# Will this change to a Trainium2 kernel pass its check?

The kernel runs 3 model parts in a row (llama1b, internvit, internlm) on the 8 cores of one Trainium2 chip. It is written with Tile and Bass and kept as a source tree under src/, which a build step joins into one file. The check builds it, runs it in the instruction-level simulator with the race detector on, and compares the outputs with a reference. The source before the change passes.

## The change

~~~diff
--- a/src/common/stream.py
+++ b/src/common/stream.py
@@ -15,12 +15,12 @@
             self.n += 1
             e.sp.wait(*marks)
             if self.n > SHARING or s not in self.gates:
-                self.gates[s] = e.gate(f"load{self.n}", [self.tensors[s]])
+                self.gates[s] = e.gate(f"load{self.n:02d}", [self.tensors[s]])
             gate = self.gates[s]
             how = {} if key[0] == "x" or key in ("w_q", "w_kv", "w_o") else dict(max_dma_last_dim=2048)
             for i, (out, src) in enumerate(parts(self.tensors[s])):
                 if i and key == "w_q":
-                    gate = e.gate(f"load{self.n}b", [self.tensors[s]])
+                    gate = e.gate(f"load{self.n:02d}b", [self.tensors[s]])
                 e.nc.sync.dma_start(out=out, in_=src, **how).then_inc(gate.sem, 16)
                 self.mark[key] = self.mark[key, i] = gate.raise_by(16)
             self.slot_of[key] = s
--- a/src/internvit/down.py
+++ b/src/internvit/down.py
@@ -6,7 +6,7 @@
     a = e.arena
     w, part = view(e.stream.tensor("w2_down"), [4, 1024]), a.partM[:, SLOT[u], :]
     e.pe.wait(e.at["fold", 1], e.at["gelu", min(u, 1)])
-    free = [e.at["r5", "sent"], e.at["r6", "sent"]] if u else [e.at["2values", 4]]
+    free = [e.at["r4", "sent"], e.at["r5", "sent"]] if u else [e.at["2values", 4]]
     for q in range(2):
         cols = slice(512 * q, 512 * q + 512)
         pairs = [(a.hid2[:, j, 128 * u : 128 * u + 128], w[:, j, cols]) for j in range(4)]
--- a/src/internvit/middle.py
+++ b/src/internvit/middle.py
@@ -8,7 +8,7 @@
     nc, a, act = e.nc, e.arena, e.act
     rw, ready, banks = ROWS[i], [], [e.banks.next(e.pe) for _ in range(2)]
     cols = [slice(512 * q, 512 * q + 512) for q in range(2)]
-    e.pe.wait(e.at["bias row"], e.at["bias rows"])
+    e.pe.wait(e.at["bias row"], e.at["bias rows"], e.at["y0 right", 0])
     flip = lambda q: i == 0 and q == 1
     pieces = lambda q: [(u + 1, a.recv2[:, u, cols[q]], e.at[name, "got"]) for u, name in PIECES[i]]
     marks = rows.gather(e, *((b, flip(q), pieces(q), (a.biased, a.y0[:, cols[q]])) for q, b in enumerate(banks)))
--- a/src/llama/tail.py
+++ b/src/llama/tail.py
@@ -3,9 +3,9 @@
 from src.common.matmul import share
 from src.common.names import OP
 from src.llama.middle import ROWS
-PIECE_SLOT = (0, 1, 2, 3, 0, 1, 0)
-PIECE_SENT = ("l0", "l0", "l1", "l1", "r0", "r0", "r4")
-PIECE_SEND = ("r0", "r0", "r2", "r2", "r4", "r5", "r6")
+PIECE_SLOT = (0, 1, 2, 3, 2, 0, 1)
+PIECE_SENT = ("l0", "l0", "l1", "l1", "r2", "r0", "r0")
+PIECE_SEND = ("r0", "r0", "r2", "r2", "r4", "r5", "r5")
 LEFT_SENDS = ((0, 2), (2, 4), (4, 5))
 def down(e, t, q, dst, free=()):
     e.pe.wait(e.at["product", 7 if t < 3 else 15])
@@ -40,7 +40,8 @@
 def right(e, n):
     i, q = divmod(n, 2)
     dst = e.arena.partL[:, PIECE_SLOT[i], 512 * q : 512 * q + 512]
-    e.at["right", i, q] = down(e, max(i - 1, 0), 2 * min(i, 1) + q, dst, [e.at[PIECE_SENT[i], "sent"]])
+    free = [e.at[PIECE_SENT[i], "sent"], e.at["2values", 4] if i == 4 else None]
+    e.at["right", i, q] = down(e, max(i - 1, 0), 2 * min(i, 1) + q, dst, free)
 def send_right(e, lo, hi):
     a, s = e.arena, PIECE_SLOT[lo]
     after = [e.at["right", hi - 1, q] for q in range(2)] + [e.at["l1", "got"]]
--- a/src/orders.py
+++ b/src/orders.py
@@ -5,6 +5,7 @@
 HAND_OVER = "L1 L2 L3 L4 L5 a0 n0 R0 p0 r2 a1 n1 r3 r4 p1"
 LAYER2 = """
     r5 Q0 R3 b0 Q1 v0 S0 D0 S1 M0 S2 D1 T0 M1 D2 S3 T1 D3 S4 M2 D4 V0 M3 T2 V1 T3 X0 V2 M4 W0 X1 V3 T4 X2 W1 X3 V4 W2 X4
-    W3 W4 r8 N0 r9 r10 P0 r11 N1 r12 P1 U0 Y0 Y1 G0 r13 b1 U1 Z0 y0 U2 z0 U3 Y2 b2 G1 G2 G3 G4"""
-LAYER3 = "K0 Z1 b3 K1 Z2 b4 J0 J1 O0 O1 b5"
+    W3 W4 Y0 Y1 r8 N0 r9 r10 P0 b1 r11 N1 r12 P1 U0 G0 r13 U1 Z0 y0 U2 z0 U3 Y2 G1 G2 G3 G4 b2"""
+LAYER3 = "K0 Z1 b3 K1 Z2 b4"
+LAST = "J0 J1 O0 O1 b5"
 
--- a/src/schedule.py
+++ b/src/schedule.py
@@ -19,22 +19,25 @@
     consts.fill(e)
     rotary.load(e, 2)
     return loads[FIRST_LOADS:]
+def in_flight(*parts):
+    return [way + part for way in ("got_", "own_", "sent_") for part in parts]
 def run(tc, ins, outs):
     e = Env(tc, ins, outs)
     nc = tc.nc
     e.y = rank0.buffers(nc, BF)
     queues = {mybir.EngineType.SP, mybir.EngineType.Activation}
     with tc.manual_schedule(engines=queues):
-        with section(e, "layer1", ["load30", "load31"]):
+        with section(e, "main", ["load3", *in_flight("y0c", "y1a", "y1b")]):
             held = start(e)
             pid = nc.sync.partition_id()
             steps.run_early(e, orders.ATTENTION1 + " " + orders.HIDDEN, pid, held)
-        with section(e, "layer2", ["got_m", "sent_m1", "sent_m3", "got_h4", "load"]):
             steps.run_late(e, orders.HAND_OVER)
             steps.run_late(e, orders.LAYER2)
+            steps.run_late(e, orders.LAYER3)
         rank0.store(e, nc.sync, pid, 0)
-        with section(e, "layer3", [a + b for a in ("got_", "own_", "sent_") for b in ("y1b", "y2")]):
-            steps.run_late(e, orders.LAYER3)
         rank0.store(e, nc.sync, pid, 1)
-        rank0.store(e, nc.scalar, nc.scalar.partition_id(), 2)
+        act_pid = nc.scalar.partition_id()
+        with section(e, "last", in_flight("y2")):
+            steps.run_late(e, orders.LAST)
+        rank0.store(e, nc.scalar, act_pid, 2)
 
--- a/src/steps.py
+++ b/src/steps.py
@@ -57,7 +57,7 @@
 SENDS = {
     "L2": lambda e: tail.send_left(e, 0), "L4": lambda e: tail.send_left(e, 1), "L5": lambda e: tail.send_left(e, 2),
     "r3": lambda e: tail.send_right(e, 0, 2), "r7": lambda e: tail.send_right(e, 2, 4), "r9": lambda e: tail.send_right(e, 4, 5),
-    "r11": lambda e: tail.send_right(e, 5, 6), "r13": lambda e: tail.send_right(e, 6, 7),
+    "r13": lambda e: tail.send_right(e, 5, 7),
     "W0": lambda e: iv_attention.send(e, 0, 1), "W2": lambda e: iv_attention.send(e, 1, 3), "W4": lambda e: iv_attention.send(e, 3, 5),
     "G0": lambda e: iv_down.send(e, 0, 1), "G2": lambda e: iv_down.send(e, 1, 3), "G4": lambda e: iv_down.send(e, 3, 5),
 }
@@ -77,9 +77,10 @@
         e.stream.release("w2_qkvo", e.at["2part", 4, "pe"], e.at["h31", "got"])
     elif step == "r13":
         e.stream.release(("w_down", 0), e.at["down"])
+        e.stream.release(("w_down", 2), e.at["down"])
         e.exchange.credit("hid free", [e.arena.h4T[:], e.arena.recv4[:]], [e.at["down"]])
     elif step == "z0":
-        for j in (2, 4, 6):
+        for j in (4, 6):
             e.stream.release(("w_down", j), e.at["down"], e.at["h4", "got"])
     elif step == "Y2":
         lm_down.clear(e)
~~~

## Review

The change merges sections, moves orders, renumbers partL slots and swaps down's waits. This look opens src/schedule.py: how are sections opened, and what does the name list given to section hold?

~~~text
$ cat -n src/schedule.py | sed -n '1,60p'
1	from concourse import mybir
2	from src import orders, steps
3	from src.common import consts, rank0, vectors, warm
4	from src.common.env import Env
5	from src.common.names import BF
6	from src.common.sections import section
7	from src.internlm import plan as lm_plan
8	from src.internvit import plan as iv_plan
9	from src.llama import plan, rotary
10	FIRST_LOADS = 13
11	def start(e):
12	    loads = [*plan.loads(e.ins), *iv_plan.loads(e.ins), *lm_plan.loads(e.ins)]
13	    e.stream.want(*loads[:FIRST_LOADS])
14	    vectors.load_gains(e, ["llama1b_g_a"], e.nc.scalar)
15	    warm.start(e, 12)
16	    rotary.load(e, 0)
17	    e.nc.scalar.preload_act_table_set(steps.EXP)
18	    rotary.load(e, 1)
19	    consts.fill(e)
20	    rotary.load(e, 2)
21	    return loads[FIRST_LOADS:]
22	def run(tc, ins, outs):
23	    e = Env(tc, ins, outs)
24	    nc = tc.nc
25	    e.y = rank0.buffers(nc, BF)
26	    queues = {mybir.EngineType.SP, mybir.EngineType.Activation}
27	    with tc.manual_schedule(engines=queues):
28	        with section(e, "layer1", ["load30", "load31"]):
29	            held = start(e)
30	            pid = nc.sync.partition_id()
31	            steps.run_early(e, orders.ATTENTION1 + " " + orders.HIDDEN, pid, held)
32	        with section(e, "layer2", ["got_m", "sent_m1", "sent_m3", "got_h4", "load"]):
33	            steps.run_late(e, orders.HAND_OVER)
34	            steps.run_late(e, orders.LAYER2)
35	        rank0.store(e, nc.sync, pid, 0)
36	        with section(e, "layer3", [a + b for a in ("got_", "own_", "sent_") for b in ("y1b", "y2")]):
37	            steps.run_late(e, orders.LAYER3)
38	        rank0.store(e, nc.sync, pid, 1)
39	        rank0.store(e, nc.scalar, nc.scalar.partition_id(), 2)
~~~

Lines 28 to 39 of src/schedule.py open three sections with name lists; what a list does was not in those lines. This look opens src/common/sections.py: how are names matched, and what happens to gates when a section closes?

~~~text
$ cat -n src/common/sections.py | sed -n '1,80p'
1	from contextlib import contextmanager
2	from src.common.lanes import Gate
3	@contextmanager
4	def section(e, name, in_flight=()):
5	    before = {lane.name: lane.count for lane in e.lanes}
6	    e.gates.clear()
7	    e.stream.touched.clear()
8	    e.arena.touched.clear()
9	    done = {}
10	    with e.tc.tile_critical(name=name, done=done):
11	        yield
12	        on_its_own = [g for g in e.gates if g.name.startswith(tuple(in_flight))]
13	        for g in e.gates:
14	            if g in on_its_own:
15	                done[g.sem, g.count] = [t[:] for t in g.tensors]
16	            elif all(lane.seen.get(g.sem.num, 0) < g.count for lane in e.lanes):
17	                e.sp.wait((g.sem, g.count))
18	        placed = [t[:] for t in e.arena.touched.values()]
19	        wide = [*placed, e.banks.tensor[:], *(e.stream.tensors[s][:] for s in sorted(e.stream.touched))]
20	        for lane in e.lanes:
21	            if lane is e.pool or lane is e.sp:
22	                waited = [g for g in e.gates if g not in on_its_own and lane.seen.get(g.sem.num, 0) >= g.count]
23	                covered = {t.name: t for g in waited for t in g.tensors}
24	                tensors = [t[:] for t in covered.values()]
25	            else:
26	                tensors = wide
27	            if lane.count > before[lane.name]:
28	                lane.settle()
29	            elif lane is not e.sp:
30	                continue
31	            end = Gate(e.tc, f"{name}_{lane.name}", tensors)
32	            lane.eng.sem_inc(end.sem, 1)
33	            done[end.raise_by(1)] = end.tensors
~~~

Lines 9 to 33 of sections.py show that names are prefixes: a gate with a listed prefix goes into done, another gate is waited for by SP unless a lane saw its count. The partL slots are renumbered in src/llama/tail.py. This look opens that file: who writes, sends and reads each partL slot, and which waits stand before each write?

~~~text
$ cat -n src/llama/tail.py | sed -n '1,80p'
1	from src.common import rows
2	from src.common.stream import view
3	from src.common.matmul import share
4	from src.common.names import OP
5	from src.llama.middle import ROWS
6	PIECE_SLOT = (0, 1, 2, 3, 0, 1, 0)
7	PIECE_SENT = ("l0", "l0", "l1", "l1", "r0", "r0", "r4")
8	PIECE_SEND = ("r0", "r0", "r2", "r2", "r4", "r5", "r6")
9	LEFT_SENDS = ((0, 2), (2, 4), (4, 5))
10	def down(e, t, q, dst, free=()):
11	    e.pe.wait(e.at["product", 7 if t < 3 else 15])
12	    pairs = []
13	    for j in range(8):
14	        key = ("w_down", j - j % 2)
15	        w = view(e.stream.tensor(key), [2, 2048])[:, j % 2, 512 * q : 512 * q + 512]
16	        pairs.append((e.arena.hid[:, j, 128 * t : 128 * t + 128], w, e.stream.mark[key]))
17	    e.at["down"], done = share(e, pairs, dst, (e.act, e.dve)[q % 2], free)
18	    return done
19	def left(e, t):
20	    for q in range(2):
21	        e.at["left", t, q] = down(e, t, q, e.arena.partL[:, t - 1, 512 * q : 512 * q + 512])
22	def send_left(e, i):
23	    a, (lo, hi) = e.arena, LEFT_SENDS[i]
24	    e.exchange.send(f"l{i}", a.recvL[:, lo:hi, :], a.partL[:, lo:hi, :], [a.recvL, a.partL], [e.at["left", hi, q] for q in range(2)], **rows.BY_ROWS)
25	def clear(e):
26	    e.pool.wait(e.at["columns", 1])
27	    for lo in (32, 96):
28	        e.pool.settle()
29	        e.at["y0 clear"] = e.pool.mark(e.nc.gpsimd.memset(e.arena.y0[lo : lo + 32, 0:1024], 0.0))
30	    e.pool.settle()
31	def sum_left(e, half):
32	    nc, a, dve, rw = e.nc, e.arena, e.dve, ROWS[half]
33	    dve.wait(e.at["y0 clear"])
34	    banks, cols = [e.banks.next(e.pe) for _ in range(2)], [slice(512 * q, 512 * q + 512) for q in range(2)]
35	    pieces = lambda q: [(t, a.recvL[:, t - 1, cols[q]], e.at[f"l{(t - 1) // 2}", "got"]) for t in ((1, 2), (3, 4, 5))[half]]
36	    marks = rows.gather(e, *((b, q, pieces(q)) for q, b in enumerate(banks)))
37	    for q, b in enumerate(banks):
38	        dve.wait(marks[q])
39	        b.free = e.at["y0", half, q] = dve.mark(nc.vector.tensor_tensor(out=a.y0[rw, cols[q]], in0=b.f[rows.home(rw, q), :], in1=a.x1[rw, cols[q]], op=OP.add))
40	def right(e, n):
41	    i, q = divmod(n, 2)
42	    dst = e.arena.partL[:, PIECE_SLOT[i], 512 * q : 512 * q + 512]
43	    e.at["right", i, q] = down(e, max(i - 1, 0), 2 * min(i, 1) + q, dst, [e.at[PIECE_SENT[i], "sent"]])
44	def send_right(e, lo, hi):
45	    a, s = e.arena, PIECE_SLOT[lo]
46	    after = [e.at["right", hi - 1, q] for q in range(2)] + [e.at["l1", "got"]]
47	    e.exchange.send(f"r{lo}", a.recvR[:, lo:hi, :], a.partL[:, s : s + hi - lo, :], [a.recvR, a.partL], after, **rows.BY_ROWS)
48	def sum_right(e, i):
49	    nc, a, dve = e.nc, e.arena, e.dve
50	    rw, side = (slice(0, 16), *ROWS)[i], min(i, 1)
51	    piece = lambda t, q: (t, a.recvR[:, t + side, 512 * q : 512 * q + 512], e.at[PIECE_SEND[t + side], "got"])
52	    banks = [e.banks.next(e.pe) for _ in range(2)]
53	    marks = rows.gather(e, *((b, q, [piece(t, q) for t in ((0,), (0, 1, 2), (3, 4, 5))[i]]) for q, b in enumerate(banks)))
54	    dve.wait(*e.at["normed2", 0], *e.at["normed2", 1])
55	    for q, b in enumerate(banks):
56	        out = slice(1024 * side + 512 * q, 1024 * side + 512 * q + 512)
57	        dve.wait(marks[q])
58	        b.free = e.at["y0 right", i] = dve.mark(nc.vector.tensor_tensor(out=a.y0[rw, out], in0=b.f[rows.home(rw, q), :], in1=a.x1[rw, out], op=OP.add))
~~~

Hazards to settle: partL and partM bytes shared with other tiles, the free marks in down.py, gates that a prefix now selects or drops, and y0 and partial-sum lifetimes. This look searches src/ for the partial-sum and receive tiles: which bytes do partL, partM, recvR, recv4, hid2 and h4T take, and who touches them?

~~~text
$ grep -rnE 'partL|partM|recvR|recv4|hid2|h4T|h3Tb|part2' src
src/llama/tail.py:21:        e.at["left", t, q] = down(e, t, q, e.arena.partL[:, t - 1, 512 * q : 512 * q + 512])
src/llama/tail.py:24:    e.exchange.send(f"l{i}", a.recvL[:, lo:hi, :], a.partL[:, lo:hi, :], [a.recvL, a.partL], [e.at["left", hi, q] for q in range(2)], **rows.BY_ROWS)
src/llama/tail.py:42:    dst = e.arena.partL[:, PIECE_SLOT[i], 512 * q : 512 * q + 512]
src/llama/tail.py:47:    e.exchange.send(f"r{lo}", a.recvR[:, lo:hi, :], a.partL[:, s : s + hi - lo, :], [a.recvR, a.partL], after, **rows.BY_ROWS)
src/llama/tail.py:51:    piece = lambda t, q: (t, a.recvR[:, t + side, 512 * q : 512 * q + 512], e.at[PIECE_SEND[t + side], "got"])
src/internvit/down.py:7:    w, part = view(e.stream.tensor("w2_down"), [4, 1024]), a.partM[:, SLOT[u], :]
src/internvit/down.py:12:        pairs = [(a.hid2[:, j, 128 * u : 128 * u + 128], w[:, j, cols]) for j in range(4)]
src/internvit/down.py:20:    e.exchange.send(f"m{lo}", recv[:, at : at + hi - lo, :], a.partM[:, s : s + hi - lo, :], [recv, a.partM], after, **BY_ROWS)
src/internvit/up.py:10:    dst = a.hid2[:, j, 128 * rest : 128 * rest + 8 * per].rearrange("p (u r i) -> p r u i", r=8, i=16)
src/internvit/up.py:25:    pairs = lambda j, ks: [(w[:, k, 128 * j : 128 * j + 128], a.h3Tb[:, :, 64 * k : 64 * k + 64]) for k in ks]
src/internvit/attention.py:18:    mix.output(e, C, u, wo, e.arena.part2[:, u, :], [e.at["fold", 0]])
src/internvit/attention.py:22:    e.exchange.send(f"o2{lo}", a.recv2[:, lo:hi, :], a.part2[:, lo:hi, :], [a.recv2, a.part2], after, **BY_ROWS)
src/internvit/middle.py:23:    dst, src = (a.h3Tb, a.hs3b) if i else (a.h3Ta, a.hs3a)
src/internvit/middle.py:25:    spreading.run(e, ["h31a", "h31"] if i else ["h30"], ROWS[i], e.at["normed3", i], "internvit_g_m", "internvit_b_m", takes, dst, src, [e.at["part2 free"]] if i else [])
src/internlm/down.py:16:    e.exchange.send(f"d4{side}", a.recv4[:, side : side + 1, :], src, [a.recv4, a.part4], marks, **BY_ROWS)
src/internlm/tail.py:7:    piece = lambda q: [(1, a.recv4[:, side, cols[q]], e.at[f"d4{side}", "got"])]
src/internlm/front.py:20:    e.exchange.send("h4", a.h4T[:], a.hs4[:].rearrange("p k n -> p (k n)"), [a.h4T, a.hs4], [last, e.at["hid free"]], repeat="R p f -> S p R f")
src/internlm/up.py:11:            pairs = [(view(e.stream.tensor(("w3", c, k // 4)), [4, 1024])[:, k % 4, at : at + 128], a.h4T[:, 0:N, 16 * k : 16 * k + 16], e.stream.mark["w3", c, k // 4]) for k in range(16)]
src/common/places.py:52:    "partL": (TOP + 61984, [128, 5, 1024], BF),
src/common/places.py:54:    "recvR": (TOP + 22048, [128, 7, 1024], BF),
src/common/places.py:65:    "part2": (TOP + 36384, [128, 5, 1024], BF),
src/common/places.py:69:    "h3Tb": (TOP + 36384, [128, 8, 512], BF),
src/common/places.py:70:    "hid2": (TOP + 82464, [128, 4, 640], BF),
src/common/places.py:72:    "partM": (TOP + 61984, [128, 5, 1024], BF),
src/common/places.py:74:    "h4T": (TOP + 49696, [128, 8, 256], BF),
src/common/places.py:75:    "recv4": (TOP + 53792, [128, 2, 1024], BF),
src/steps.py:75:        e.exchange.credit("part2 free", [e.arena.h3Tb[:]], [e.at[o, "sent"] for o in ("o20", "o21", "o23")])
src/steps.py:80:        e.exchange.credit("hid free", [e.arena.h4T[:], e.arena.recv4[:]], [e.at["down"]])
~~~

The grep shows partL and partM both at TOP + 61984 with shape 128 by 5 by 1024 in places.py lines 52 and 72. This look opens src/common/places.py: which other tiles share bytes with them?

~~~text
$ cat -n src/common/places.py | sed -n '1,80p'
1	from math import prod
2	from src.common.names import BF, F32
3	SLOT, SLOTS = 8192, 12
4	TOP = SLOT * SLOTS
5	LATE = (TOP + 96448, TOP + 104640)
6	PLAN = {
7	    "ident": (TOP, [128, 128], BF),
8	    "mask": (TOP + 256, [128, 128], BF),
9	    "pick": (TOP + 512, [128, 208], BF),
10	    "cols": (TOP + 928, [128, 8], F32),
11	    "gains": (TOP + 960, [128, 80], BF),
12	    "z": (TOP + 1312, [128, 2, 4, 65], BF),
13	    "small": (TOP + 2368, [128, 48], F32),
14	    "eps": (TOP + 2560, [128, 1], F32),
15	    "small2": (TOP + 112832, [128, 64], F32),
16	    "biased": (TOP + 113088, [128, 128], BF),
17	    "bias49": (TOP + 113344, [128, 32], BF),
18	    "x1": (TOP + 2592, [128, 2048], F32),
19	    "own": (TOP + 10784, [128, 2048], BF),
20	    "y0": (TOP + 10784, [128, 2048], BF),
21	    "xn": (TOP + 14880, [128, 2048], BF),
22	    "junk": (TOP + 14880, [128, 2048], BF),
23	    "xn2": (TOP + 14880, [128, 1024], BF),
24	    "brow": (TOP + 16928, [33, 1024], BF),
25	    "hs": (TOP + 18976, [128, 2, 16, 48], BF),
26	    "vecrows": (TOP + 18976, [128, 128], BF),
27	    "hs2a": (TOP + 18976, [128, 8, 32], BF),
28	    "hs2b": (TOP + 19488, [128, 8, 48], BF),
29	    "hs3a": (TOP + 20256, [128, 8, 16], BF),
30	    "hs3b": (TOP + 20512, [128, 8, 64], BF),
31	    "hs4": (TOP + 21536, [128, 16, 16], BF),
32	    "blank": (TOP + 22048, [128, 512], BF),
33	    "hTA": (TOP + 22048, [128, 8, 768], BF),
34	    "silu": (TOP + 34336, [128, 2, 384], F32),
35	    "pT": (TOP + 37408, [128, 2, 6, 4, 128], BF),
36	    "part": (TOP + 49696, [128, 3, 2048], BF),
37	    "recvA": (TOP + 61984, [128, 3, 2048], BF),
38	    "recvB": (TOP + 74272, [128, 3, 2048], BF),
39	    "xT": (TOP + 86560, [128, 2, 16, 128], BF),
40	    "qT": (TOP + 94752, [128, 4, 768], BF),
41	    "kT": (TOP + 100896, [128, 1, 768], BF),
42	    "v": (TOP + 102432, [128, 6, 1, 65], BF),
43	    "qk": (TOP + 103232, [128, 2, 5, 64], F32),
44	    "rot_a": (TOP + 105792, [128, 5, 64], F32),
45	    "rot_b": (TOP + 107072, [128, 5, 64], F32),
46	    "turned": (TOP + 108352, [128, 2, 5, 64], BF),
47	    "trig": (TOP + 109632, [128, 3, 6, 32], BF),
48	    "mix": (TOP + 110784, [128, 2, 4, 64], BF),
49	    "mixT": (TOP + 111808, [128, 2, 2, 128], BF),
50	    "hTB": (TOP + 37408, [128, 8, 768], BF),
51	    "hid": (TOP + 49696, [128, 8, 768], BF),
52	    "partL": (TOP + 61984, [128, 5, 1024], BF),
53	    "recvL": (TOP + 72224, [128, 5, 1024], BF),
54	    "recvR": (TOP + 22048, [128, 7, 1024], BF),
55	    "flat": (TOP + 91680, [128, 1024], BF),
56	    "h2Ta": (TOP + 36384, [128, 8, 256], BF),
57	    "h2Tb": (TOP + 40480, [128, 8, 384], BF),
58	    "v2": (TOP + 46624, [128, 5, 2, 65], BF),
59	    "v2T": (TOP + 47936, [128, 640], BF),
60	    "mix2": (TOP + 47936, [128, 2, 2, 64], BF),
61	    "mix2T": (TOP + 48448, [128, 2, 1, 128], BF),
62	    "q2T": (TOP + 82464, [128, 2, 640], BF),
63	    "k2T": (TOP + 85024, [128, 2, 640], BF),
64	    "p2T": (TOP + 66080, [128, 2, 5, 2, 128], BF),
65	    "part2": (TOP + 36384, [128, 5, 1024], BF),
66	    "recv2": (TOP + 72224, [128, 5, 1024], BF),
67	    "x1b": (TOP + 87584, [128, 1024], F32),
68	    "h3Ta": (TOP + 93728, [128, 8, 128], BF),
69	    "h3Tb": (TOP + 36384, [128, 8, 512], BF),
70	    "hid2": (TOP + 82464, [128, 4, 640], BF),
71	    "recvM": (TOP + 46624, [128, 1, 1024], BF),
72	    "partM": (TOP + 61984, [128, 5, 1024], BF),
73	    "y1": (TOP + 91680, [128, 1024], BF),
74	    "h4T": (TOP + 49696, [128, 8, 256], BF),
75	    "recv4": (TOP + 53792, [128, 2, 1024], BF),
76	    "part4": (TOP + 57888, [128, 2048], BF),
77	    "hid3T": (TOP + 22048, [128, 8, 128], BF),
78	    "silu3": (TOP + 24096, [128, 2, 384], F32),
79	    "y2": (TOP + 2592, [128, 2048], BF),
80	}
~~~

This look opens src/internvit/down.py: which partM slot does each unit write, and what does each send read?

~~~text
$ cat -n src/internvit/down.py | sed -n '1,20p'
1	from src.common.stream import view
2	from src.common.matmul import share
3	from src.common.rows import BY_ROWS
4	SLOT = (4, 0, 1, 2, 3)
5	def run(e, u):
6	    a = e.arena
7	    w, part = view(e.stream.tensor("w2_down"), [4, 1024]), a.partM[:, SLOT[u], :]
8	    e.pe.wait(e.at["fold", 1], e.at["gelu", min(u, 1)])
9	    free = [e.at["r5", "sent"], e.at["r6", "sent"]] if u else [e.at["2values", 4]]
10	    for q in range(2):
11	        cols = slice(512 * q, 512 * q + 512)
12	        pairs = [(a.hid2[:, j, 128 * u : 128 * u + 128], w[:, j, cols]) for j in range(4)]
13	        m, e.at["down2", u, q] = share(e, pairs, part[:, cols], (e.act, e.dve)[q], free)
14	    if u == 4:
15	        e.stream.release("w2_down", m)
16	def send(e, lo, hi):
17	    a, s = e.arena, SLOT[lo]
18	    recv, at = (a.recv2, lo) if lo else (a.recvM, 0)
19	    after = [e.at["down2", hi - 1, q] for q in range(2)] + [e.at["h31", "got"] if lo else None]
20	    e.exchange.send(f"m{lo}", recv[:, at : at + hi - lo, :], a.partM[:, s : s + hi - lo, :], [recv, a.partM], after, **BY_ROWS)
~~~

This look opens src/common/matmul.py: how does share use the free list?

~~~text
$ cat -n src/common/matmul.py | sed -n '1,22p'
1	from src.common.names import AF
2	def chain(e, out, pairs, start=True, stop=True):
3	    last = len(pairs) - 1
4	    for i, (lhsT, rhs, *marks) in enumerate(pairs):
5	        e.pe.wait(*marks)
6	        ins = e.nc.tensor.matmul(out=out, lhsT=lhsT, rhs=rhs, start=start and i == 0, stop=stop and i == last)
7	    return e.pe.mark(ins)
8	def share(e, pairs, dst, lane, free=()):
9	    rows = dst.shape[0]
10	    b = e.banks.next(e.pe)
11	    done = chain(e, b.f[0:rows, 0 : dst.shape[1]], pairs)
12	    lane.wait(done, *free)
13	    b.free = lane.mark(lane.copy(dst, b.f[0:rows, 0 : dst.shape[1]]))
14	    return done, b.free
15	def product(e, gate, up, silu, out, view, free_silu=(), free_out=()):
16	    nc, act, dve = e.nc, e.act, e.dve
17	    (bg, mg), (bu, mu) = gate, up
18	    act.wait(mg, *free_silu)
19	    bg.free = act.mark(nc.scalar.activation(out=silu, in_=bg.f[:, 0:384], func=AF.Silu))
20	    dve.wait(mu, bg.free, *free_out)
21	    bu.free = dve.mark(nc.vector.tensor_mul(out=out, in0=view(bu.f[:, 0:384]), in1=view(silu)))
22	    return bu.free
~~~

places.py shows p2T over partL slots 2 to 4 (66080 lies 4096 after 61984), and down.py line 4 has partM slots 4, 0, 1, 2, 3. This look opens src/internvit/middle.py: what does the second norm read of y0 and biased?

~~~text
$ cat -n src/internvit/middle.py | sed -n '1,25p'
1	from src.common import rows
2	from src.common.names import AF
3	from src.common.norm import layer_norm
4	from src.internvit import spread as spreading
5	ROWS = (slice(0, 32), slice(0, 112))
6	PIECES = ([(0, "o20")], [(0, "o20"), (1, "o21"), (2, "o21"), (3, "o23"), (4, "o23")])
7	def norm(e, i):
8	    nc, a, act = e.nc, e.arena, e.act
9	    rw, ready, banks = ROWS[i], [], [e.banks.next(e.pe) for _ in range(2)]
10	    cols = [slice(512 * q, 512 * q + 512) for q in range(2)]
11	    e.pe.wait(e.at["bias row"], e.at["bias rows"])
12	    flip = lambda q: i == 0 and q == 1
13	    pieces = lambda q: [(u + 1, a.recv2[:, u, cols[q]], e.at[name, "got"]) for u, name in PIECES[i]]
14	    marks = rows.gather(e, *((b, flip(q), pieces(q), (a.biased, a.y0[:, cols[q]])) for q, b in enumerate(banks)))
15	    for q, b in enumerate(banks):
16	        act.wait(marks[q])
17	        b.free = act.mark(nc.scalar.activation(out=a.x1b[rw, cols[q]], in_=b.f[rows.home(rw, flip(q)), :], func=AF.Copy))
18	        ready.append(b.free)
19	    e.at["x1b", i] = b.free
20	    e.at["normed3", i] = layer_norm(e, a.x1b, rw, ready, [e.at["turned h21"], e.at.get("turned h30") if i else None])
21	def spread(e, i):
22	    a = e.arena
23	    dst, src = (a.h3Tb, a.hs3b) if i else (a.h3Ta, a.hs3a)
24	    takes = [(32, 48, src[:, :, 0:16]), (64, 112, src[:, :, 16:64])] if i else [(16, 32, src[:])]
25	    spreading.run(e, ["h31a", "h31"] if i else ["h30"], ROWS[i], e.at["normed3", i], "internvit_g_m", "internvit_b_m", takes, dst, src, [e.at["part2 free"]] if i else [])
~~~

middle.py line 14 reads all rows of y0 and line 11 gains the wait on y0 right 0. places.py lines 25 to 28 put hs2a over hs. This look opens src/internvit/spread.py: which wait guards the write of hs2a and hs2b against the DMA of hs that sends h0 and h1?

~~~text
$ cat -n src/internvit/spread.py | sed -n '1,18p'
1	from src.common import vectors
2	from src.common.turn import columns, scaled
3	def run(e, names, rw, ready, gain, bias, takes, dst, src, after):
4	    dve = e.dve
5	    g, b = vectors.gain(e, gain), vectors.gain(e, bias)
6	    dve.wait(e.at[gain], e.at[bias])
7	    n, width = 8 // len(names), src.shape[2]
8	    def evacuate(bank, k0, turned):
9	        dve.wait(turned)
10	        rows = bank.b[:].rearrange("p (k n) -> p k n", k=8)
11	        for i, name in enumerate(names):
12	            ks = slice(n * i, n * i + n)
13	            marks = [scaled(e, out[:, ks, :], rows[:, ks, lo:hi], g[:, ks], b[:, ks]) for lo, hi, out in takes]
14	            part = slice(n * width * i, n * width * (i + 1))
15	            e.exchange.send(name, dst[:, :, part], src[:, ks, :].rearrange("p k n -> p (k n)"), [dst, src], [marks[-1][1], *after], repeat="R p f -> S p R f")
16	        return marks[-1][0]
17	    columns(e, e.arena.xn2, rw, 8, ready, evacuate)
18	    e.at["turned " + names[-1]] = e.pe.last()
~~~

This look opens src/internvit/front.py: which free marks does the first spread pass?

~~~text
$ cat -n src/internvit/front.py | sed -n '1,16p'
1	from src.common.norm import layer_norm
2	from src.internvit import spread as spreading
3	from src.internvit.config import HALF_ROWS
4	def norm(e, half):
5	    e.at["normed2", half] = layer_norm(e, e.arena.y0, HALF_ROWS[half], [e.at["y0", half, q] for q in range(2)], [e.at["columns", 1], e.at["y0", half, 1]])
6	def spread(e, half):
7	    a, rw = e.arena, HALF_ROWS[half]
8	    hs, dst, take = (a.hs2b, a.h2Tb, (0, 48)) if half else (a.hs2a, a.h2Ta, (16, 48))
9	    spreading.run(e, [f"h2{half}"], rw, e.at["normed2", half], "internvit_g_a", "internvit_b_a", [(*take, hs[:])], dst, hs, [e.at["l0", "got"]])
10	def ones(e):
11	    nc, a, pool = e.nc, e.arena, e.pool
12	    pool.wait(e.at["hTB free"])
13	    pool.settle()
14	    for place, value in ((a.q2T[64:128], 0.0), (a.k2T[64:128], 0.0), (a.k2T[64:65], 1.0), (a.v2[:, :, :, 64:65], 1.0)):
15	        e.at["ones2"] = pool.mark(nc.gpsimd.memset(place, value))
16	        pool.settle()
~~~

This look opens src/llama/middle.py: what is read of hs and own, and how are h0 and h1 sent?

~~~text
$ cat -n src/llama/middle.py | sed -n '1,53p'
1	from concourse import bass
2	from src.common import rows, vectors
3	from src.common.names import AF, AXIS, OP
4	from src.common.norm import inv_sqrt, over_rms
5	from src.common.turn import columns, scaled
6	from src.llama.config import TILES, WIDTH
7	ROWS = (slice(0, 48), slice(64, 112))
8	def own(e, pid):
9	    nc, a = e.nc, e.arena
10	    gate = e.gate("own", [a.own])
11	    e.pool.wait(e.at["pick"], e.at["fills"])
12	    e.pool.settle()
13	    e.at["x1_zero"] = e.pool.mark(nc.gpsimd.memset(a.x1[32:64, :], 0.0))
14	    e.pool.settle()
15	    e.sp.wait(e.at["fills"])
16	    for t in range(TILES):
17	        r = rows.first_row(t)
18	        nc.sync.dma_start(out=a.own[r : r + 16, :], in_=e.ins["llama1b_x"][bass.ds(pid * 16 + 128 * t, 16), :]).then_inc(gate.sem, 16)
19	        e.at["own"] = gate.raise_by(16)
20	def residual(e, half):
21	    nc, a, act, dve = e.nc, e.arena, e.act, e.dve
22	    rw, recv = ROWS[half], a.recvB if half else a.recvA
23	    e.pe.wait(e.at["pick"])
24	    dve.wait(e.at["own"], e.at["pick"], e.at["x1_zero"])
25	    sq = a.small[rw, 40:44]
26	    cols = [slice(512 * q, 512 * q + 512) for q in range(4)]
27	    for q0 in (0, 2):
28	        banks = [e.banks.next(e.pe) for _ in range(2)]
29	        pieces = lambda q: [(3 * half + s, recv[:, s, cols[q]], e.at[f"o{3 * half + s}", "got"]) for s in range(3)]
30	        marks = rows.gather(e, *((b, i, pieces(q0 + i)) for i, b in enumerate(banks)))
31	        for i, b in enumerate(banks):
32	            q = q0 + i
33	            dve.wait(marks[i])
34	            b.free = dve.mark(nc.vector.tensor_tensor(out=a.x1[rw, cols[q]], in0=b.f[rows.home(rw, i), :], in1=a.own[rw, cols[q]], op=OP.add))
35	            act.wait(b.free)
36	            squared = act.mark(nc.scalar.activation(out=a.junk[rw, cols[q]], in_=a.x1[rw, cols[q]], func=AF.Square, accum_out=sq[:, q : q + 1]))
37	    dve.wait(squared)
38	    total = dve.mark(nc.vector.tensor_reduce(out=a.small[rw, 44:45], in_=sq, axis=AXIS.X, op=OP.add))
39	    e.at["rs1", half] = inv_sqrt(e, a.small[rw, 45:46], a.small[rw, 44:45], 1.0 / WIDTH, total, rw)
40	def scale(e, half):
41	    rw = ROWS[half]
42	    e.at["normed1", half] = over_rms(e, e.arena.x1, e.arena.xn, e.arena.small[rw, 45:46], rw, 1024, e.at["rs1", half], [e.at.get(("columns", half - 1))])
43	def spread(e, half):
44	    a, dve = e.arena, e.dve
45	    g = vectors.gain(e, "llama1b_g_m")
46	    dve.wait(e.at["llama1b_g_m"])
47	    def evacuate(b, k0, turned):
48	        dve.wait(turned)
49	        return scaled(e, a.hs[:, half, k0 : k0 + 8, :], b.b[:].rearrange("p (k n) -> p k n", k=8)[:, :, 0:48], g[:, k0 : k0 + 8])[0]
50	    last = columns(e, a.xn, ROWS[half], 16, e.at["normed1", half], evacuate)
51	    e.at["columns", half] = e.pe.last()
52	    dst = a.hTB if half else a.hTA
53	    e.exchange.send(f"h{half}", dst[:], a.hs[:, half].rearrange("p k n -> p (k n)"), [dst, a.hs], [last], repeat="R p f -> S p R f")
~~~

spread.py line 13 writes hs2a through scaled, after DVE has waited for the gain and bias marks (line 6) and for turned (line 9). This look opens src/common/turn.py: on which engine does scaled write, and with which waits?

~~~text
$ cat -n src/common/turn.py | sed -n '1,24p'
1	from src.common.names import OP
2	def turn(e, bank, pieces, width=128):
3	    for i, piece in enumerate(pieces):
4	        n = piece.shape[0]
5	        at = bank.b[0 : piece.free_size(), width * i : width * i + n]
6	        lo = piece.start_partition()
7	        ins = e.nc.tensor.transpose(out=at, in_=piece, identity=e.arena.ident[lo : lo + n, lo : lo + n])
8	    return e.pe.mark(ins)
9	def columns(e, src, rows, blocks, ready, evacuate):
10	    block = src[:, 0 : 128 * blocks].rearrange("p (f k) -> p k f", k=blocks)
11	    e.pe.wait(*ready)
12	    for k0 in range(0, blocks, 8):
13	        b = e.banks.next(e.pe)
14	        b.free = evacuate(b, k0, turn(e, b, [block[rows, k0 + k, :] for k in range(8)]))
15	    return b.free
16	def scaled(e, out, src, gain, bias=None):
17	    nc, dve = e.nc, e.dve
18	    n = out.shape[2]
19	    wide = lambda v: v.unsqueeze(2).broadcast_to([128, v.shape[1], n])
20	    read = dve.mark(nc.vector.tensor_tensor(out=out, in0=src, in1=wide(gain), op=OP.mult))
21	    if bias is None:
22	        return read, read
23	    dve.wait(read)
24	    return read, dve.mark(nc.vector.tensor_tensor(out=out, in0=out, in1=wide(bias), op=OP.add))
~~~

turn.py line 20 shows that scaled writes hs2a on DVE with no wait on sent_h0. The order of the h0 send, which reads the half of hs under hs2a and hs2b, before the DVE writes of these two is not shown by the lines printed. Does the changed kernel pass the check?

## Verdict

1. The change merges layer1, layer2 and K, moves Y0, Y1, b1 and b2, and sends pieces 5 and 6 together as r5.
2. partL: pieces 0 to 6 use slots 0, 1, 2, 3, 2, 0, 1. Piece 4 waits for r2 sent and 2values 4 (p2T covers slot 2); pieces 5 and 6 wait for r0 sent. G1 to G4 wait for r4 and r5 sent on both lanes, and both lanes waited for r2 sent and 2values 4 in piece 4, which frees slot 3.
3. y0: N0 now reads rows that Y0 writes; the new PE wait on y0 right 0 orders this. Y1 writes columns 1024 to 2047, which N does not read.
4. Queues: Y0 and Y1 need r0 and r2, sent earlier. r13 sends r5 before Y2 and G1 need it. No cycle was found.
5. Sections: in the main section, gates whose names begin with load3, or with got_, own_ or sent_ and then y0c, y1a or y1b, go into done; SP waits for other unseen gates. Zero padding keeps load03 out of the prefix.
6. Main risk, open: hs2a and hs2b overwrite hs. The lines printed do not show what orders these writes after the h0 send. An order likely exists, so a pass is likely.

Forecast: passes.

## The check

~~~text
tile_stack_llama1b_internvit_internlm.py: 50 modules, 1386 lines
Relative error of output 0 in the simulator: 4.035e-03
Relative error of output 1 in the simulator: 5.367e-03
Relative error of output 2 in the simulator: 6.607e-03
1 passed
~~~

## What the pass rests on

The check passed. The wait on y0 right 0 in src/internvit/middle.py line 11 is the candidate, as Y0 now stands before N0. This look opens src/common/banks.py: how many banks are there, and could the wait for a free bank give PE the same order?

~~~text
$ cat -n src/common/banks.py | sed -n '1,15p'
1	from src.common.names import BF, F32
2	class Bank:
3	    def __init__(self, ap):
4	        self.f, self.b, self.free = ap, ap.bitcast(BF), None
5	class Banks:
6	    def __init__(self, nc):
7	        self.tensor = nc.alloc_psum_tensor("banks", [128, 8, 512], F32)
8	        self.ring, self.n = [Bank(self.tensor[:, i, :]) for i in range(8)], 0
9	    def next(self, lane):
10	        b = self.ring[self.n % 8]
11	        assert b.free != "held", f"bank {self.n % 8} is taken again before its reader is known"
12	        self.n += 1
13	        lane.wait(b.free)
14	        b.free = "held"
15	        return b
~~~

This look opens src/common/rows.py: which rows of y0 does the gather read for N0, and which waits does it add on PE?

~~~text
$ cat -n src/common/rows.py | sed -n '1,27p'
1	BY_ROWS = dict(rearrange="R (S i) t n -> S (R i) t n", i=16)
2	def first_row(t):
3	    return 64 * (t // 3) + 16 * (t % 3)
4	def home(rows, flip=False):
5	    return slice(rows.start ^ 64, (rows.stop - 1 ^ 64) + 1) if flip else rows
6	def gather(e, *sums):
7	    a, todo = e.arena, [[] for _ in range(4)]
8	    for bank, flip, pieces, *base in sums:
9	        mine = {}
10	        for t, src, *marks in pieces:
11	            r = first_row(t) ^ (64 * flip)
12	            mine.setdefault(r // 32, []).append((a.pick[:, 96 - r % 32 : 128 - r % 32], src, marks))
13	        for g, picks in mine.items():
14	            own = 32 * (g ^ (2 * flip))
15	            chain = [(m[:, own : own + 32] if m.shape[1] > 32 else m[:, 0:32], x, ()) for m, x in base] + picks
16	            for i, (lhsT, rhs, marks) in enumerate(chain):
17	                todo[g].append((bank, lhsT, rhs, marks, i == 0, i == len(chain) - 1))
18	    last = {}
19	    for i in range(max(map(len, todo))):
20	        for g in range(4):
21	            if i < len(todo[g]):
22	                bank, lhsT, rhs, marks, start, stop = todo[g][i]
23	                e.pe.wait(*marks)
24	                last.pop(bank, None)
25	                last[bank] = e.nc.tensor.matmul(out=bank.f[32 * g : 32 * g + 32, :], lhsT=lhsT, rhs=rhs, start=start, stop=stop)
26	    marks = {bank: e.pe.mark(ins) for bank, ins in last.items()}
27	    return [marks[bank] for bank, *_ in sums]
~~~

This look searches src/ for bias row: does line 11 of src/internvit/middle.py occur once?

~~~text
$ grep -rnE 'bias row' src
src/internvit/fold.py:21:    gate = e.gate("bias rows", [a.y0, a.brow])
src/internvit/fold.py:25:        e.at["bias row"] = gate.raise_by(16)
src/internvit/middle.py:11:    e.pe.wait(e.at["bias row"], e.at["bias rows"], e.at["y0 right", 0])
src/common/consts.py:32:    e.at["bias rows"] = pool.mark(nc.gpsimd.tensor_tensor(out=groups(a.biased[:]), in0=ident, in1=ones, op=OP.add))
~~~

banks.py line 8 has 8 banks, and Y0, Y1, r8 and N0 take 2, 2, 1 and 2, so 7 in a row and N0 reuses none that Y0 freed. rows.py line 15 gives y0 with all its rows to the product, and line 11 of middle.py occurs once. Without the wait on y0 right 0, does the check report the pair of Y0 and N0?

The wait on y0 right 0 in src/internvit/middle.py line 11 makes PE read y0 in N0 after DVE has written rows 0 to 15, columns 0 to 1023, in Y0 (src/llama/tail.py line 59). The change moved Y0 before N0, and the 8 banks give no other order, since Y0, Y1, r8 and N0 take 7 of them. Without the wait the race detector should report an unordered DVE write and PE read of y0.

~~~diff
--- a/src/internvit/middle.py
+++ b/src/internvit/middle.py
@@ -8,7 +8,7 @@
     nc, a, act = e.nc, e.arena, e.act
     rw, ready, banks = ROWS[i], [], [e.banks.next(e.pe) for _ in range(2)]
     cols = [slice(512 * q, 512 * q + 512) for q in range(2)]
-    e.pe.wait(e.at["bias row"], e.at["bias rows"], e.at["y0 right", 0])
+    e.pe.wait(e.at["bias row"], e.at["bias rows"])
     flip = lambda q: i == 0 and q == 1
     pieces = lambda q: [(u + 1, a.recv2[:, u, cols[q]], e.at[name, "got"]) for u, name in PIECES[i]]
     marks = rows.gather(e, *((b, flip(q), pieces(q), (a.biased, a.y0[:, cols[q]])) for q, b in enumerate(banks)))
~~~

Data race: the build should succeed, and the race detector should stop the run with a RaceCondition on y0 between the PE matmul of rows.gather in N0 and the DVE tensor_tensor of sum_right for Y0.

~~~text
tile_stack_llama1b_internvit_internlm.py: 50 modules, 1386 lines
E   concourse.bass_interp.WorkerRaceCondition: Worker process crashed during simulation: 2 (exit code 1), 4 (exit code 1), 6 (exit code 1), 8 (exit code 1)
E   Worker 2 raised bass_rust.RaceCondition: Single-core race (core 1)
E   READ(timed_kernel/y0_121) without proper synchronization with prior op WRITE(timed_kernel/y0_121) which is DVE instruction #201, but this READ is only synchronized with DVE instructions through #199.
E   Prior Instruction I-5142 : DVE TensorTensor wait:S[pe]>=242 out=[dt.bfloat16@timed_kernel/y0_121_set:[[2048, 16], [1, 512]]] in=[dt.float32@banks_set:[[4096, 16], [1, 512]], dt.float32@timed_kernel/x1_119_set:[[2048, 16], [1, 512]]] op=AluOpType.add  update:S[dve]++1 layer=timed_kernel
E   Current Instruction I-5170 :  PE Matmult wait:S[bias rows]>=32 out=[dt.float32@banks_set+2560:[[4096, 32], [1, 512]]] in=[dt.bfloat16@timed_kernel/y0_121_set:[[2048, 128], [1, 512]], dt.bfloat16@timed_kernel/biased_117_set:[[128, 128], [1, 32]]] start_tensor_calc=True stop_tensor_calc=False tile_size=(128, 32) tile_position=(0, 0)  layer=timed_kernel
E   Prior WRITE AP: PhysicalAccessPattern(ap=[[2048, 16], [1, 512]], offset=0, dtype=dt.bfloat16, dynamic_ap_info=None, memref='timed_kernel/y0_121', memsetref='timed_kernel/y0_121_set', shape_register=None, bass_ap=None)
E   Current READ AP: PhysicalAccessPattern(ap=[[2048, 128], [1, 512]], offset=0, dtype=dt.bfloat16, dynamic_ap_info=None, memref='timed_kernel/y0_121', memsetref='timed_kernel/y0_121_set', shape_register=None, bass_ap=None)
E   Shadow view of prior WRITE:1707
E   Shadow view of current READ:1723
E   Prior Instruction Traceback:
E     File "test_sim_stack_llama1b_internvit_internlm.py", line 1161, in test_tile_stack_llama1b_internvit_internlm
E       _rtest()
E     File "test_sim_stack_llama1b_internvit_internlm.py", line 867, in test_tile_stack_llama1b_internvit_internlm
E       _ret = tile_stack_llama1b_internvit_internlm_kernel(tc, ins, outs)
E     File "src/main.py:6, in tile_stack_llama1b_internvit_internlm_kernel
E       schedule__run(tc, ins, outs)
E     File "src/schedule.py:35, in schedule__run
E       steps__run_late(e, orders__LAYER2)
E     File "src/steps.py:93, in steps__run_late
E       steps__LATE[step[0]](e, int(step[1:]))
E     File "src/llama/tail.py:59, in llama_tail__sum_right
E       b.free = e.at["y0 right", i] = dve.mark(nc.vector.tensor_tensor(out=a.y0[rw, out], in0=b.f[common_rows__home(rw, q), :], in1=a.x1[rw, out], op=common_names__OP.add))
E   Current Instruction Traceback:
E     File "test_sim_stack_llama1b_internvit_internlm.py", line 1161, in test_tile_stack_llama1b_internvit_internlm
E       _rtest()
E     File "test_sim_stack_llama1b_internvit_internlm.py", line 867, in test_tile_stack_llama1b_internvit_internlm
E       _ret = tile_stack_llama1b_internvit_internlm_kernel(tc, ins, outs)
E     File "src/main.py:6, in tile_stack_llama1b_internvit_internlm_kernel
E       schedule__run(tc, ins, outs)
E     File "src/schedule.py:35, in schedule__run
E       steps__run_late(e, orders__LAYER2)
E     File "src/steps.py:93, in steps__run_late
E       steps__LATE[step[0]](e, int(step[1:]))
E     File "src/internvit/middle.py:14, in internvit_middle__norm
E       marks = common_rows__gather(e, *((b, flip(q), pieces(q), (a.biased, a.y0[:, cols[q]])) for q, b in enumerate(banks)))
E     File "src/common/rows.py:25, in common_rows__gather
E       last[bank] = e.nc.tensor.matmul(out=bank.f[32 * g : 32 * g + 32, :], lhsT=lhsT, rhs=rhs, start=start, stop=stop)
E   caused by RuntimeError: in instruction I-5170: OpDebugInfo(OpDebugInfoData { op_name: None, tensorizer_id: None, filename: Some("tile_stack_llama1b_internvit_internlm.py"), lineno: Some(363), bass_funcname: Some("common_rows__gather"), kernel_name: Some("test_tile_stack_llama1b_internvit_internlm:timed_kernel"), 
E   (The other workers' errors are in this exception's `raised`, and on stderr.)
1 failed
~~~

## Why

The changed kernel moves Y0 ahead of N0, so DVE writes rows 0 to 15 of y0 (src/llama/tail.py) before PE reads all 128 rows in N0 (src/internvit/middle.py, through rows.gather). The wait on y0 right 0 orders that read. With it the check passed; with that wait alone removed, worker 2 raised a RaceCondition: the read was synchronized with DVE instructions through #199, the write was #201. The runs do not isolate the new partL slots, the merged sections or the reuse of hs. In these versions the pair on y0 held where Y0 came after N0 and DVE waited for a later PE mark, or before N0 with PE waiting for y0 right 0, and failed where Y0 came before N0 without that wait.

Read before the verdict: src/schedule.py:1-60, src/common/sections.py:1-80, src/llama/tail.py:1-80, src/common/places.py:1-80, src/internvit/down.py:1-20, src/common/matmul.py:1-22, src/internvit/middle.py:1-25, src/internvit/spread.py:1-18, src/internvit/front.py:1-16, src/llama/middle.py:1-53, src/common/turn.py:1-24.
